# Will this change to a Trainium2 kernel pass its check?

The kernel runs 3 model parts in a row (ditl, mixerb, mamba370) on the 8 cores of one Trainium2 chip. It is written with Tile and Bass and kept as a source tree under src/, which a build step joins into one file. The check builds it, runs it in the instruction-level simulator with the race detector on, and compares the outputs with a reference. The source before the change passes.

## The change

~~~diff
--- a/src/common/memory_map.py
+++ b/src/common/memory_map.py
@@ -46,6 +46,8 @@
 _put("mod", [128, 48], F32, "norm1", "end")
 _put("stat1", [128, 4, 16], F32, "norm1", "norm1")
 _put("gated", [128, 2, 8], F32, "norm1", "end")
+_put("shift2", [128, 8], BF16, "proj", "proj")
+_put("b_up", [128, 4], F32, "proj", "ffn")
 _put("cen", [128, 8, 32], F32, "proj", "end")
 _put("sq", [128, 8, 32], BF16, "proj", "end")
 _put("root", [128, 32], F32, "proj", "end")
--- a/src/common/mlp.py
+++ b/src/common/mlp.py
@@ -3,15 +3,25 @@
 N = 256
 def up_gelu(prog, sec, w, tiles, hid, bias, banks, ready=None, free=()):
     nc, pe, act = prog.nc, prog.pe, prog.act
+    outs = [prog.banks.f32(banks[m])[:, 0:N] for m in range(hid.shape[1])]
+    last, done = len(tiles) - 1, {}
+    def step(m, k):
+        inst = nc.tensor.matmul(outs[m], w[:, k, m * 128 : (m + 1) * 128], tiles[k], start=k == 0, stop=k == last)
+        if k == last:
+            done[m] = pe.up(inst)
+    if ready:
+        for k in range(last + 1):
+            pe.after(ready[k])
+            for m in range(len(outs)):
+                pe.after(free[m] if k == 0 and m < len(free) else None)
+                step(m, k)
+    else:
+        for m in range(len(outs)):
+            for k in range(last + 1):
+                step(m, k)
     made = []
-    for m in range(hid.shape[1]):
-        out = prog.banks.f32(banks[m])[:, 0:N]
-        pe.after(free[m] if m < len(free) else None)
-        for k, tile in enumerate(tiles):
-            if ready and m == 0:
-                pe.after(ready[k])
-            inst = nc.tensor.matmul(out, w[:, k, m * 128 : (m + 1) * 128], tile, start=k == 0, stop=k == len(tiles) - 1)
-        act.after(pe.up(inst))
+    for m, out in enumerate(outs):
+        act.after(done[m])
         made.append(act.up(nc.scalar.activation(hid[:, m, :], out, ACTF.Gelu_apprx_tanh, bias=bias[:, m : m + 1])))
     sec.hold(pe, w)
     for i, pair in enumerate(sorted({b // 2 for b in banks})):
--- a/src/common/own_norm.py
+++ b/src/common/own_norm.py
@@ -1,5 +1,5 @@
 from concourse import mybir
-from src.common.elementwise import across, along
+from src.common.elementwise import across
 from src.common.norms import inverse_root
 ALU = mybir.AluOpType
 N = 32
@@ -21,16 +21,14 @@
     dve.after(m)
     m = dve.up(nc.vector.tensor_tensor(sq, cen, cen, ALU.mult))
     return total, squares, feature_sum(prog, sec, squares, [sq[:, f, :] for f in range(tiles)], m)
-def layer_norm(prog, sec, x, rounded, out, gain, bias, eps, banks, ready, ready_rounded):
+def plain_norm(prog, sec, x, rounded, out, eps, banks, ready, ready_rounded):
     nc, sb, dve = prog.nc, prog.sb, prog.dve
     tiles = x.shape[1]
     cen, root = sb("cen")[:, 0:tiles, :], sb("root")
     _, squares, m = _spread(prog, sec, x, rounded, banks, ready, ready_rounded)
     m = inverse_root(prog, root[:], squares, eps, m, scale=1.0 / (128 * tiles))
     dve.after(m)
-    dve.after(dve.up(nc.vector.tensor_tensor(cen, cen, across(root[:], tiles), ALU.mult)))
-    dve.after(dve.up(nc.vector.tensor_tensor(cen, cen, along(gain, N), ALU.mult)))
-    m = dve.up(nc.vector.tensor_tensor(out, cen, along(bias, N), ALU.add))
+    m = dve.up(nc.vector.tensor_tensor(out, cen, across(root[:], tiles), ALU.mult))
     sec.hold(prog.act, root)
     _hold(prog, sec, banks, sb("cen"), root)
     return m
--- a/src/ditl/ffn.py
+++ b/src/ditl/ffn.py
@@ -2,17 +2,17 @@
 from src.common import idle
 from src.common.mlp import down_parts, up_gelu
 from src.common.elementwise import along
-from src.ditl.config import B_UP, FT, OWN
+from src.ditl.config import FT, OWN
 ALU = mybir.AluOpType
 UP_BANKS, DOWN = (0, 1, 2, 3), ((4, (0, 1)), (5, (2, 3)), (6, (4, 5)), (7, (6, 7)))
 def up(prog, half):
     sb, h2, hid = prog.sb, prog.sb("h2_all_" + half), prog.sb("hid_" + half)
     with prog.section("ffn_up_" + half) as sec:
         idle.table(prog, "gelu")
-        up_gelu(prog, sec, sb("w_up"), [h2[:, :, ft, :] for ft in range(FT)], hid, sb("col_a")[:, B_UP : B_UP + 4], UP_BANKS)
+        up_gelu(prog, sec, sb("w_up"), [h2[:, :, ft, :] for ft in range(FT)], hid, sb("b_up")[:], UP_BANKS)
         if half == "a":
             idle.table(prog, "exp")
-        sec.hold(prog.act, hid, sb("col_a"))
+        sec.hold(prog.act, hid, sb("b_up"))
         sec.hold(prog.pe, h2)
 def down(prog, half):
     nc, sb, pool = prog.nc, prog.sb, prog.pool
--- /dev/null
+++ b/src/ditl/fold.py
@@ -0,0 +1,21 @@
+from concourse import mybir
+from src.ditl.config import B_UP, FT, SCALE2, SHIFT2
+from src.ditl.mod import view
+ALU = mybir.AluOpType
+BANK = 7
+def fold(prog):
+    nc, sb, pe, dve = prog.nc, prog.sb, prog.pe, prog.dve
+    w, shift, bias, mod = sb("w_up"), sb("shift2"), sb("b_up"), view(prog)
+    out = prog.banks.f32(BANK)[:, 0:4]
+    with prog.section("fold") as sec:
+        pe.after(dve.up(nc.vector.tensor_copy(shift[:], mod[:, SHIFT2, :])))
+        for m in range(4):
+            for ft in range(FT):
+                inst = nc.tensor.matmul(out[:, m : m + 1], w[:, ft, m * 128 : (m + 1) * 128], shift[:, ft : ft + 1], start=ft == 0, stop=ft == FT - 1)
+        dve.after(pe.up(inst))
+        m = dve.up(nc.vector.tensor_tensor(bias[:], out, sb("col_a")[:, B_UP : B_UP + 4], ALU.add))
+        sec.free(m, bias, shift, prog.banks.pair(BANK // 2))
+        for ft in range(FT):
+            m = dve.up(nc.vector.tensor_scalar(w[:, ft, :], w[:, ft, :], mod[:, SCALE2, ft : ft + 1], None, ALU.mult))
+        sec.free(m, w, sb("mod"), sb("col_a"))
+
--- a/src/ditl/norm2.py
+++ b/src/ditl/norm2.py
@@ -1,10 +1,8 @@
-from src.common.own_norm import layer_norm
-from src.ditl.config import EPS, SCALE2, SHIFT2
-from src.ditl.mod import view
+from src.common.own_norm import plain_norm
+from src.ditl.config import EPS
 BANKS = (2, 3)
 def normalize(prog, sec, half, rounded, ready):
-    sb, mod = prog.sb, view(prog)
-    h2 = sb("h2_" + half)
-    m = layer_norm(prog, sec, sb("x1_" + half)[:], sb("x1h_" + half)[:], h2[:], mod[:, SCALE2, :], mod[:, SHIFT2, :], EPS, BANKS, ready, rounded)
+    h2 = prog.sb("h2_" + half)
+    m = plain_norm(prog, sec, prog.sb("x1_" + half)[:], prog.sb("x1h_" + half)[:], h2[:], EPS, BANKS, ready, rounded)
     sec.free(m, h2)
 
--- a/src/ditl/plan.py
+++ b/src/ditl/plan.py
@@ -1,13 +1,13 @@
 from src.common import consts
-from src.ditl import attention, ffn, finish, mod, norm1, own, proj, qkv
+from src.ditl import attention, ffn, finish, fold, mod, norm1, own, proj, qkv
 def modulate(prog):
     mod.first(prog)
     prog.exchange.gather("mod_a", prog.sb("mod_mine_a"))
 def begin(prog):
     consts.columns(prog, "m", 7)
-    consts.columns(prog, "a", 7)
     mod.add_ones(prog)
     norm1.normalize(prog)
+    consts.columns(prog, "a", 7)
     qkv.project(prog)
 def attend(prog):
     attention.attend(prog)
@@ -20,6 +20,8 @@
     for half in "ba":
         proj.project(prog, half)
         prog.exchange.gather("h2_" + half, prog.sb("h2_" + half))
+        if half == "b":
+            fold.fold(prog)
 def feed_forward(prog):
     sb, exchange = prog.sb, prog.exchange
     ffn.up(prog, "b")
--- a/src/ditl/proj.py
+++ b/src/ditl/proj.py
@@ -26,11 +26,13 @@
             tiles = slice(4 * b, 4 * b + 4)
             att = prog.banks.f32(BANKS[b])[:, 0:128].rearrange("p (f t) -> p f t", f=4)
             dve.after(done[b])
-            m = dve.up(nc.vector.tensor_tensor(x1[:, tiles, :], att, along(mod[:, GATE1, tiles], OWN), ALU.mult))
-            dve.after(m)
-            m = dve.up(nc.vector.tensor_tensor(x1h[:, tiles, :], x1[:, tiles, :], sb("xoT")[:, tiles, own], ALU.add))
-            ready = dve.up(nc.vector.tensor_tensor(x1[:, tiles, :], x1[:, tiles, :], sb("xoT")[:, tiles, own], ALU.add))
+            dve.after(dve.up(nc.vector.tensor_tensor(x1[:, tiles, :], att, along(mod[:, GATE1, tiles], OWN), ALU.mult)))
+            rounded = dve.up(nc.vector.tensor_tensor(x1h[:, tiles, :], x1[:, tiles, :], sb("xoT")[:, tiles, own], ALU.add))
+        dve.after(rounded)
+        ready = dve.up(nc.vector.tensor_tensor(x1[:], x1[:], sb("xoT")[:, :, own], ALU.add))
         sec.free(ready, prog.banks.pair(0))
-        norm2.normalize(prog, sec, half, m, ready)
+        if half == "a":
+            idle.keep_warm(prog, sec, WARM_BANK, 5)
+        norm2.normalize(prog, sec, half, rounded, ready)
         idle.keep_warm(prog, sec, WARM_BANK, 2 if half == "b" else 4)
 
--- a/src/mixerb/token_mix.py
+++ b/src/mixerb/token_mix.py
@@ -8,8 +8,8 @@
     h, u, tu, td, bias = sb("ht"), sb("u"), sb(f"tu{block}"), sb(f"td{block}"), sb(f"b_t{block}")
     sec.hold(pe, h, tu, td, bias, u, every, sb("ident"))
     made = []
-    pe.after(free)
     for m in range(3):
+        pe.after(free if m == 2 else None)
         for j in range(2):
             for n in range(2):
                 nc.tensor.matmul(banks.wide(m, HALF)[:, n, :], tu[:, j, m * 128 : (m + 1) * 128], bias[:, n * HALF : (n + 1) * HALF],
--- a/src/mixerb/token_norm.py
+++ b/src/mixerb/token_norm.py
@@ -17,7 +17,7 @@
     nc, sb, pe, act, dve = prog.nc, prog.sb, prog.pe, prog.act, prog.dve
     st, h, xn, gain = sb("row_stats"), sb("ht"), sb("xn"), sb(f"g_t{block}")
     idle.table(prog, "gelu")
-    idle.keep_warm(prog, sec, WARM_ROWS, 8)
+    idle.keep_warm(prog, sec, WARM_ROWS, 6)
     x = [prog.banks.b16(b)[:, 0:D] for b in ROW_BANKS]
     turned = [pe.up(turn_tile(prog, prog.banks.b16(ROW_BANKS[j]), [every], j)) for j in range(2)]
     counted = columns(prog, sec)
~~~

## Review

The diff adds the tiles shift2 and b_up to src/common/memory_map.py, a new section fold, and moves the call consts.columns(prog, "a", 7). How does _put place tiles, and which neighbours may the two new tiles share bytes with?

~~~text
$ cat -n src/common/memory_map.py | sed -n '1,80p'
1	from concourse import mybir
2	ORDER = (
3	    "boot", "mod", "norm1", "qkv", "attn", "proj", "ffn", "fin",
4	    "tok0", "chan0", "sum0", "tok1", "chan1", "sum1",
5	    "min", "mixing", "mout", "msum", "end",
6	)
7	PHASE = {name: i for i, name in enumerate(ORDER)}
8	F32, BF16 = mybir.dt.float32, mybir.dt.bfloat16
9	SLAB = 212_000
10	BUFFERS = {}
11	_at = {"next": 0}
12	def _put(name, shape, dtype, born, dies, at=None):
13	    size = 4 if dtype == F32 else 2
14	    for d in shape[1:]:
15	        size *= d
16	    off = _at["next"] if at is None else at
17	    BUFFERS[name] = (off, shape, dtype, PHASE[born], PHASE[dies])
18	    _at["next"] = off + size + -size % 32
19	    return _at["next"]
20	_put("ident", [128, 128], BF16, "boot", "end", at=0)
21	_put("zeros", [128, 512], BF16, "boot", "end")
22	_put("steps", [128, 384], BF16, "boot", "end")
23	_put("mask3", [128, 384], BF16, "boot", "end")
24	_put("ones", [128, 128], BF16, "boot", "end")
25	_put("pick32", [128, 2, 32], F32, "boot", "boot")
26	_put("pick", [128, 2, 32], BF16, "boot", "end")
27	_put("b_v", [1, 128], BF16, "boot", "qkv")
28	_put("one", [1, 1], F32, "boot", "end")
29	_put("one_row", [1, 128], F32, "boot", "end")
30	_put("stat_row", [1, 2, 32], F32, "fin", "sum0")
31	_put("rms_row", [1, 1, 32], F32, "sum1", "sum1")
32	_put("ones_row", [1, 512], BF16, "boot", "end")
33	_put("vec_a", [22, 128], BF16, "boot", "attn")
34	_put("vec_m", [48, 128], BF16, "boot", "mod")
35	_put("vec_b", [78, 128], BF16, "boot", "attn")
36	_put("col_a", [128, 22], F32, "boot", "end")
37	_put("col_m", [128, 48], F32, "boot", "qkv")
38	_put("col_b", [128, 78], F32, "boot", "end")
39	_put("eps", [128, 2], F32, "boot", "end")
40	_put("heads", [128, 12], BF16, "boot", "end")
41	_put("skip", [128, 4], F32, "boot", "end")
42	_put("cond_in", [1, 128], BF16, "boot", "mod")
43	_put("cond", [128, 1], BF16, "mod", "mod")
44	_put("mod_mine_a", [128, 16], F32, "mod", "mod")
45	_put("mod_mine_b", [128, 32], F32, "mod", "mod")
46	_put("mod", [128, 48], F32, "norm1", "end")
47	_put("stat1", [128, 4, 16], F32, "norm1", "norm1")
48	_put("gated", [128, 2, 8], F32, "norm1", "end")
49	_put("cen", [128, 8, 32], F32, "proj", "end")
50	_put("sq", [128, 8, 32], BF16, "proj", "end")
51	_put("root", [128, 32], F32, "proj", "end")
52	_put("stat2", [128, 64], F32, "attn", "attn")
53	_put("w_mod_a", [128, 2048], BF16, "boot", "mod", at=11_776)
54	_put("w_mod_b", [128, 4096], BF16, "boot", "mod")
55	_put("w_q", [128, 8, 128], BF16, "boot", "qkv")
56	_put("w_k", [128, 8, 128], BF16, "boot", "qkv")
57	_put("w_v", [128, 8, 128], BF16, "boot", "qkv")
58	_put("w_o", [128, 8, 1024], BF16, "boot", "proj")
59	_put("w_up", [128, 8, 512], BF16, "boot", "ffn")
60	_put("w_dn", [128, 4, 1024], BF16, "boot", "sum0")
61	for _i in range(2):
62	    _put(f"g_t{_i}", [128, 768], BF16, "boot", "sum1")
63	    _put(f"b_t{_i}", [128, 768], BF16, "boot", "sum1")
64	    _put(f"tu{_i}", [128, 2, 384], BF16, "boot", "sum1")
65	    _put(f"td{_i}", [128, 3, 256], BF16, "boot", "sum1")
66	    _put(f"cu{_i}", [128, 6, 384], BF16, "boot", "sum1")
67	    _put(f"cd{_i}", [128, 3, 768], BF16, "boot", "sum1")
68	_put("w_in", [128, 8, 772], BF16, "boot", "min")
69	_put("w_om", [128, 2, 1024], BF16, "boot", "mout")
70	for _i in range(4):
71	    _x = _put(f"x{_i}", [128, 1024], BF16, "boot", "norm1", at=110_208 if _i == 0 else None)
72	_put("xh", [128, 4, 1024], BF16, "norm1", "norm1")
73	_put("hT", [128, 8, 512], BF16, "norm1", "qkv")
74	_put("qT", [128, 512], BF16, "qkv", "attn")
75	_put("kT", [128, 512], BF16, "qkv", "attn")
76	_put("val", [128, 4, 128], BF16, "qkv", "attn")
77	for _i in range(4):
78	    _put(f"prob{_i}", [128, 512], BF16, "attn", "attn")
79	for _i in range(4):
80	    _put(f"probT{_i}", [128, 4, 128], BF16, "attn", "attn")
~~~

Placement is sequential: stat2 ended at 10048 before the change, and the two new 32-byte slots (16 bytes padded) move it to 10112, below w_mod_a at 11776, so no overlap there. Open hazards: the order and bank of the columns call for a, bank 7 in fold, w_up overwritten after matmuls, release counts. Which lines touch w_up, col_a, mod or columns?

~~~text
$ grep -rnE 'w_up|col_a|vec_a|columns\(|sb\("mod"\)|h2_all|up_gelu|layer_norm|keep_warm\(|WARM_BANK|B_UP|SCALE2|WARM_ROWS' src
src/ditl/norm1.py:6:WARM_BANK, WARM = 4, {0: 4, 2: 2}
src/ditl/norm1.py:36:        idle.keep_warm(prog, sec, WARM_BANK, 6)
src/ditl/norm1.py:43:                idle.keep_warm(prog, sec, WARM_BANK, WARM[j])
src/ditl/proj.py:8:BANKS, WARM_BANK = (0, 1), 5
src/ditl/proj.py:16:        sec.hold(dve, sb("mod"), sb("xoT"), x1, x1h)
src/ditl/proj.py:35:        idle.keep_warm(prog, sec, WARM_BANK, 2 if half == "b" else 4)
src/ditl/config.py:6:B_Q, B_K, B_O, B_UP, B_DN = 0, 1, 2, 10, 14
src/ditl/config.py:7:SHIFT1, SCALE1, GATE1, SHIFT2, SCALE2, GATE2 = range(6)
src/ditl/norm2.py:1:from src.common.own_norm import layer_norm
src/ditl/norm2.py:2:from src.ditl.config import EPS, SCALE2, SHIFT2
src/ditl/norm2.py:8:    m = layer_norm(prog, sec, sb("x1_" + half)[:], sb("x1h_" + half)[:], h2[:], mod[:, SCALE2, :], mod[:, SHIFT2, :], EPS, BANKS, ready, rounded)
src/ditl/plan.py:7:    consts.columns(prog, "m", 7)
src/ditl/plan.py:8:    consts.columns(prog, "a", 7)
src/ditl/mod.py:33:    out = sb("mod")[:, first : first + every.shape[2]]
src/ditl/mod.py:36:    sec.free(m, every, sb("col_m"), sb("mod"))
src/ditl/mod.py:51:    return prog.sb("mod")[:].rearrange("p (c t) -> p c t", c=6)
src/ditl/own.py:21:    mod, col, xoT, gated = view(prog), sb("col_a"), sb("xoT"), sb("gated")
src/ditl/own.py:27:        sec.free(m, sb("mod"), col, xoT, gated)
src/ditl/finish.py:22:        sec.free(m, y0, x1, sb("mod"), sb("cen"))
src/ditl/ffn.py:3:from src.common.mlp import down_parts, up_gelu
src/ditl/ffn.py:5:from src.ditl.config import B_UP, FT, OWN
src/ditl/ffn.py:9:    sb, h2, hid = prog.sb, prog.sb("h2_all_" + half), prog.sb("hid_" + half)
src/ditl/ffn.py:12:        up_gelu(prog, sec, sb("w_up"), [h2[:, :, ft, :] for ft in range(FT)], hid, sb("col_a")[:, B_UP : B_UP + 4], UP_BANKS)
src/ditl/ffn.py:15:        sec.hold(prog.act, hid, sb("col_a"))
src/ditl/loads.py:3:from src.ditl.config import B_DN, B_K, B_O, B_Q, B_UP
src/ditl/loads.py:6:    names = (("b_q", B_Q, 1), ("b_k", B_K, 1), ("b_o", B_O, 8), ("b_up", B_UP, 4), ("b_down", B_DN, 8))
src/ditl/loads.py:11:        (sb("vec_a"), vector_rows(sb("vec_a"), [(ins["ditl_" + name], row, n) for name, row, n in names])),
src/ditl/loads.py:29:    return [(mod, parts)] + [matrix(sb(name), ins["ditl_" + key][:, :], run=1024) for name, key in (("w_o", "w_o"), ("w_up", "w_up"), ("w_dn", "w_down"))]
src/ditl/loads.py:32:    out = {"ditl_" + n: (None, cores) for n in ("cond", "w_q", "w_k", "w_v", "w_up")}
src/ditl/qkv.py:7:WARM_BANK = 5
src/ditl/qkv.py:12:    hT, mod, col = sb("hT"), view(prog), sb("col_a")
src/ditl/qkv.py:30:        idle.keep_warm(prog, sec, WARM_BANK, 6)
src/ditl/qkv.py:43:        sec.free(m, sb("kT"), sb("mod"), col, banks.pair(K_BANK // 2))
src/ditl/qkv.py:46:        sec.free(m, sb("qT"), sb("mod"), col, banks.pair(Q_BANK // 2))
src/mixerb/sums.py:6:from src.mixerb.config import B_DN, FT, OWN, ROW_BANKS, SUM_BANK, WARM_BANK
src/mixerb/sums.py:18:            idle.keep_warm(prog, sec, WARM_BANK, 12)
src/mixerb/config.py:6:G_C, B_C, B_UP, B_DN, B_TU = (0, 12), (6, 18), (24, 27), (30, 36), (42, 45)
src/mixerb/config.py:11:WARM_ROWS = 0
src/mixerb/config.py:12:WARM_BANK = 4
src/mixerb/channel_norm.py:4:from src.mixerb.config import B_C, B_TD, EPS, FT, G_C, HALF, MEAN, RSTD, SHIFT, TURN_BANKS, VAR, WARM_BANK, X1_PAIRS
(70 lines in all)
~~~

The list of 70 lines was cut at 40; it shows vec_a rows loaded in src/ditl/loads.py, col_a read in qkv.py, own.py and ffn.py. Also open are the hold and free semantics, keep_warm bank sharing and columns. Where in src/common are these functions and classes defined?

~~~text
$ grep -rnE '^ *(def|class) (after|up|hold|free|section|columns|keep_warm|pair|table|gather|__call__|__getitem__|f32|turn_tile|_.*)\b|^class |import .*(layer_norm|up_gelu|plain_norm|token_mix|along)|up_gelu\(|layer_norm\(' src/common
src/common/idle.py:2:def table(prog, name):
src/common/idle.py:4:def keep_warm(prog, sec, bank, n):
src/common/arena.py:4:def _bytes(shape, dtype):
src/common/arena.py:16:class Arena:
src/common/arena.py:17:    def __init__(self, nc):
src/common/arena.py:26:    def __getitem__(self, name):
src/common/banks.py:4:class Banks:
src/common/banks.py:5:    def __init__(self, nc):
src/common/banks.py:7:    def pair(self, i):
src/common/banks.py:9:    def f32(self, bank):
src/common/stream.py:2:class Queue:
src/common/stream.py:3:    def __init__(self, tc, name, engine):
src/common/stream.py:8:class Stream:
src/common/stream.py:9:    def __init__(self, prog):
src/common/lanes.py:3:class Lane:
src/common/lanes.py:4:    def __init__(self, tc, name, engine):
src/common/lanes.py:7:    def up(self, inst):
src/common/lanes.py:11:    def after(self, *marks):
src/common/lanes.py:15:class Section:
src/common/lanes.py:16:    def __init__(self, prog, name):
src/common/lanes.py:18:    def __enter__(self):
src/common/lanes.py:24:    def free(self, mark, *tensors):
src/common/lanes.py:26:    def hold(self, lane, *tensors):
src/common/lanes.py:30:    def __exit__(self, kind, value, trace):
src/common/mlp.py:4:def up_gelu(prog, sec, w, tiles, hid, bias, banks, ready=None, free=()):
src/common/memory_map.py:12:def _put(name, shape, dtype, born, dies, at=None):
src/common/consts.py:37:def columns(prog, name, bank, table=None):
src/common/exchange.py:11:class Exchange:
src/common/exchange.py:12:    def __init__(self, prog):
src/common/exchange.py:20:    def _send(self, name, mine, **pattern):
src/common/exchange.py:24:    def gather(self, name, mine):
src/common/program.py:9:class Program:
src/common/program.py:10:    def __init__(self, tc, ins, outs):
src/common/program.py:20:    def section(self, name):
src/common/store.py:1:def turn_tile(prog, bank, parts, j):
src/common/own_norm.py:2:from src.common.elementwise import across, along
src/common/own_norm.py:13:def _spread(prog, sec, x, rounded, banks, ready, ready_rounded):
src/common/own_norm.py:24:def layer_norm(prog, sec, x, rounded, out, gain, bias, eps, banks, ready, ready_rounded):
src/common/own_norm.py:52:def _hold(prog, sec, banks, *work):
~~~

Which lines in src/mixerb call up_gelu, layer_norm, the token mix and norm entry points, and with which ready and free arguments?

~~~text
$ grep -rnE 'up_gelu|layer_norm|token_mix|token_norm|ROW_BANKS|WARM_ROWS|free=|_BANKS? ?=|BANKS =|own_norm|\bfree\b' src/mixerb
src/mixerb/sums.py:6:from src.mixerb.config import B_DN, FT, OWN, ROW_BANKS, SUM_BANK, WARM_BANK
src/mixerb/sums.py:20:        sec.free(m, x1, parts, sb("pick"), sb("ident"))
src/mixerb/sums.py:23:        sec.free(m, out, prog.banks.pair(SUM_BANK // 2), sb("col_b"))
src/mixerb/sums.py:27:        turn_rows(prog, sec, [prog.sb("y1_all")], rows, ROW_BANKS, (prog.act, prog.dve))
src/mixerb/config.py:9:ROW_BANKS, STAT_BANK, X1_PAIRS, TURN_BANKS = (6, 7), 5, (3, 0), (2, 3)
src/mixerb/config.py:10:ENTER_BANKS = (0, 3)
src/mixerb/config.py:11:WARM_ROWS = 0
src/mixerb/config.py:12:WARM_BANK = 4
src/mixerb/config.py:13:UP_BANKS, SUM_BANK = (4, 5, 6), 2
src/mixerb/plan.py:1:from src.mixerb import channel_mix, channel_norm, sums, token_mix, token_norm
src/mixerb/plan.py:4:        ready, counted, read = token_norm.normalize(prog, sec, block, every)
src/mixerb/plan.py:5:        mixed = token_mix.mix(prog, sec, block, every, ready, counted, read)
src/mixerb/plan.py:13:    token_norm.stats(prog, block, x)
src/mixerb/channel_mix.py:2:from src.common.mlp import down_parts, up_gelu
src/mixerb/channel_mix.py:8:    made = up_gelu(prog, sec, sb(f"cu{block}"), [hc[:, ft, :] for ft in range(FT)], hid, bias, UP_BANKS, ready, (None, None, copied[0]))
src/mixerb/channel_mix.py:9:    down_parts(prog, sec, sb(f"cd{block}"), hid, sb(f"partm{block}"), made, DOWN, free=(copied[0], copied[1], None, made[0]))
src/mixerb/token_norm.py:3:from src.common.own_norm import layer_stats
src/mixerb/token_norm.py:5:from src.mixerb.config import ENTER_BANKS, EPS, FT, ROW_BANKS, STAT_BANK, WARM_ROWS
src/mixerb/token_norm.py:13:        sec.free(mean, row, x)
src/mixerb/token_norm.py:14:        sec.free(root, row)
src/mixerb/token_norm.py:20:    idle.keep_warm(prog, sec, WARM_ROWS, 8)
src/mixerb/token_norm.py:21:    x = [prog.banks.b16(b)[:, 0:D] for b in ROW_BANKS]
src/mixerb/token_norm.py:22:    turned = [pe.up(turn_tile(prog, prog.banks.b16(ROW_BANKS[j]), [every], j)) for j in range(2)]
src/mixerb/token_norm.py:24:    idle.keep_warm(prog, sec, WARM_ROWS, 2)
src/mixerb/token_mix.py:5:def mix(prog, sec, block, every, ready, free, read):
src/mixerb/token_mix.py:11:    pe.after(free)
~~~

The mixers' channel_mix.py line 8 calls up_gelu with ready and with frees (None, None, copied[0]) over banks 4, 5, 6, so banks 4 and 5 now start after ready[0] alone. Who reads bank 5 or 4 in channel_norm.py, and in which order are ready marks made?

~~~text
$ cat -n src/mixerb/channel_norm.py | sed -n '1,75p'
1	from concourse import mybir
2	from src.common import idle
3	from src.common.norms import inverse_root, root_and_shift, stats_from
4	from src.mixerb.config import B_C, B_TD, EPS, FT, G_C, HALF, MEAN, RSTD, SHIFT, TURN_BANKS, VAR, WARM_BANK, X1_PAIRS
5	ALU, ACTF = mybir.AluOpType, mybir.ActivationFunctionType
6	def normalize(prog, sec, block, mixed):
7	    nc, sb, banks = prog.nc, prog.sb, prog.banks
8	    pe, act, dve = prog.pe, prog.act, prog.dve
9	    x1, xc, hc, st, col = sb("x1m"), sb("xc"), sb("hc"), sb("stat3"), sb("col_b")
10	    wide = [banks.wide(p, HALF) for p in X1_PAIRS]
11	    halves = lambda t, j: t[:, j, :].rearrange("p (n f) -> p n f", n=2)
12	    stats = []
13	    for j in range(2):
14	        dve.after(mixed[j])
15	        stats.append(stats_from(prog, [wide[j][:, 0, :], wide[j][:, 1, :]], st[:, j, :]))
16	        if j == 0:
17	            s = st[:, 0, :]
18	            root = inverse_root(prog, s[:, RSTD : RSTD + 1], s[:, VAR : VAR + 1], EPS, stats[0])
19	    shift = root_and_shift(prog, st[:, 1, :], EPS)
20	    dve.after(root)
21	    normed = [dve.up(nc.vector.tensor_scalar(halves(xc, 0), wide[0], s[:, MEAN : MEAN + 1], s[:, RSTD : RSTD + 1], ALU.subtract, ALU.mult))]
22	    td_bias = [col[:, B_TD[block] + j : B_TD[block] + j + 1] for j in range(2)]
23	    copied = [dve.up(nc.vector.tensor_scalar(halves(x1, 0), wide[0], td_bias[0], None, ALU.add))]
24	    s = st[:, 1, :]
25	    act.after(shift)
26	    normed.append(act.up(nc.scalar.activation(halves(xc, 1), wide[1], ACTF.Identity, bias=s[:, SHIFT : SHIFT + 1], scale=s[:, RSTD : RSTD + 1])))
27	    idle.table(prog, "gelu")
28	    idle.keep_warm(prog, sec, WARM_BANK, 14)
29	    for j in range(2):
30	        pe.after(normed[j])
31	        for ft in range(FT):
32	            c = ft % 3 * 256 + j * 128
33	            inst = nc.tensor.transpose(banks.b16(TURN_BANKS[ft // 3])[:, c : c + 128], xc[:, j, ft * 128 : (ft + 1) * 128], sb("ident")[:])
34	            if ft == 2:
35	                half = pe.up(inst)
36	        whole = pe.up(inst)
37	    made = []
38	    for ft in range(FT):
39	        src = banks.b16(TURN_BANKS[ft // 3])[:, ft % 3 * 256 : (ft % 3 + 1) * 256]
40	        gain, bias = col[:, G_C[block] + ft : G_C[block] + ft + 1], col[:, B_C[block] + ft : B_C[block] + ft + 1]
41	        dve.after(half if ft == 0 else whole if ft == 3 else None)
42	        made.append(dve.up(nc.vector.tensor_scalar(hc[:, ft, :], src, gain, bias, ALU.mult, ALU.add)))
43	    dve.after(normed[1])
44	    copied.append(dve.up(nc.vector.tensor_scalar(halves(x1, 1), wide[1], td_bias[1], None, ALU.add)))
45	    sec.hold(pe, xc, sb("ident"))
46	    sec.hold(dve, xc, hc, col, x1, st, *banks.pairs)
47	    sec.hold(act, xc, st, sb("eps"), *banks.pairs)
48	    return made, copied
~~~

The same lines show copied, the marks of the two DVE writes of x1 (lines 23 and 44), and the holds of all bank pairs for DVE and ACT (lines 46 and 47). The token mix now waits for its free mark only at m == 2. What do src/mixerb/token_norm.py and its stat columns do, and what marks do they return as ready, counted and read?

~~~text
$ cat -n src/mixerb/token_norm.py | sed -n '1,70p'
1	from concourse import mybir
2	from src.common import idle
3	from src.common.own_norm import layer_stats
4	from src.common.store import turn_tile
5	from src.mixerb.config import ENTER_BANKS, EPS, FT, ROW_BANKS, STAT_BANK, WARM_ROWS
6	ALU, ACTF = mybir.AluOpType, mybir.ActivationFunctionType
7	D = FT * 128
8	MEAN, RSTD, SHIFT = 0, 2, 4
9	def stats(prog, block, x):
10	    row = prog.sb("stat_row")
11	    with prog.section(f"enter{block}") as sec:
12	        mean, root = layer_stats(prog, sec, x[:, 0:FT, :], row[:], EPS, ENTER_BANKS)
13	        sec.free(mean, row, x)
14	        sec.free(root, row)
15	        sec.hold(prog.pe, x)
16	def normalize(prog, sec, block, every):
17	    nc, sb, pe, act, dve = prog.nc, prog.sb, prog.pe, prog.act, prog.dve
18	    st, h, xn, gain = sb("row_stats"), sb("ht"), sb("xn"), sb(f"g_t{block}")
19	    idle.table(prog, "gelu")
20	    idle.keep_warm(prog, sec, WARM_ROWS, 8)
21	    x = [prog.banks.b16(b)[:, 0:D] for b in ROW_BANKS]
22	    turned = [pe.up(turn_tile(prog, prog.banks.b16(ROW_BANKS[j]), [every], j)) for j in range(2)]
23	    counted = columns(prog, sec)
24	    idle.keep_warm(prog, sec, WARM_ROWS, 2)
25	    dve.after(counted)
26	    shifted = dve.up(nc.vector.scalar_tensor_tensor(st[:, SHIFT : SHIFT + 2], st[:, MEAN : MEAN + 2], -1.0, st[:, RSTD : RSTD + 2], ALU.mult, ALU.mult))
27	    dve.after(turned[0])
28	    m = dve.up(nc.vector.tensor_scalar(h[:, 0, :], x[0], st[:, MEAN : MEAN + 1], st[:, RSTD : RSTD + 1], ALU.subtract, ALU.mult))
29	    act.after(shifted, turned[1])
30	    on_act = act.up(nc.scalar.activation(xn[:], x[1], ACTF.Identity, bias=st[:, SHIFT + 1 : SHIFT + 2], scale=st[:, RSTD + 1 : RSTD + 2]))
31	    dve.after(m)
32	    ready = [dve.up(nc.vector.tensor_tensor(h[:, 0, :], h[:, 0, :], gain[:], ALU.mult))]
33	    dve.after(on_act)
34	    ready.append(dve.up(nc.vector.tensor_tensor(h[:, 1, :], xn[:], gain[:], ALU.mult)))
35	    sec.hold(pe, every, sb("ident"))
36	    sec.hold(act, xn, st)
37	    sec.hold(dve, xn, st, h, gain)
38	    return ready, counted, (m, on_act)
39	def columns(prog, sec):
40	    nc, sb, pe, dve = prog.nc, prog.sb, prog.pe, prog.dve
41	    out, row = prog.banks.f32(STAT_BANK), sb("stat_all")
42	    for w in range(2):
43	        line = row[:, w].rearrange("p r t -> p (r t)")
44	        for j in range(2):
45	            inst = nc.tensor.matmul(out[:, 2 * w + j : 2 * w + j + 1], line[:, j * 128 : (j + 1) * 128], sb("one")[:], start=True, stop=True)
46	    m = pe.up(inst)
47	    sec.hold(pe, row, sb("one"))
48	    dve.after(m)
49	    return dve.up(nc.vector.tensor_copy(sb("row_stats")[:, 0:4], out[:, 0:4]))
~~~

One open point on this side is the banks that the token mix writes at m 0, 1 and 2 and the engine order behind them. What does src/mixerb/token_mix.py do before and after the moved wait, and which banks does it read or copy?

~~~text
$ cat -n src/mixerb/token_mix.py | sed -n '1,60p'
1	from concourse import mybir
2	from src.common import idle
3	from src.mixerb.config import B_TU, HALF, X1_PAIRS
4	ACTF = mybir.ActivationFunctionType
5	def mix(prog, sec, block, every, ready, free, read):
6	    nc, sb, banks = prog.nc, prog.sb, prog.banks
7	    pe, act = prog.pe, prog.act
8	    h, u, tu, td, bias = sb("ht"), sb("u"), sb(f"tu{block}"), sb(f"td{block}"), sb(f"b_t{block}")
9	    sec.hold(pe, h, tu, td, bias, u, every, sb("ident"))
10	    made = []
11	    pe.after(free)
12	    for m in range(3):
13	        for j in range(2):
14	            for n in range(2):
15	                nc.tensor.matmul(banks.wide(m, HALF)[:, n, :], tu[:, j, m * 128 : (m + 1) * 128], bias[:, n * HALF : (n + 1) * HALF],
16	                                 start=j == 0, stop=False)
17	    pe.after(*read)
18	    residual(prog, every, 0)
19	    for m in range(3):
20	        for j in range(2):
21	            pe.after(ready[j] if m == 0 else None)
22	            for n in range(2):
23	                inst = nc.tensor.matmul(banks.wide(m, HALF)[:, n, :], tu[:, j, m * 128 : (m + 1) * 128], h[:, j, n * HALF : (n + 1) * HALF],
24	                                        start=False, stop=j == 1)
25	        act.after(pe.up(inst))
26	        b = B_TU[block] + m
27	        made.append(act.up(nc.scalar.activation(u[:, m, :].rearrange("p (n f) -> p n f", n=2), banks.wide(m, HALF), ACTF.Gelu_apprx_tanh,
28	                                                bias=sb("col_b")[:, b : b + 1])))
29	    idle.table(prog, "exp")
30	    sec.hold(act, sb("col_b"), u)
31	    pe.after(made[0])
32	    residual(prog, every, 1)
33	    parts = [(j, n, banks.wide(X1_PAIRS[j], HALF)[:, n, :]) for j in range(2) for n in range(2)]
34	    mixed = []
35	    for m in range(3):
36	        pe.after(made[m])
37	        for j, n, out in parts:
38	            inst = nc.tensor.matmul(out, td[:, m, j * 128 : (j + 1) * 128], u[:, m, n * HALF : (n + 1) * HALF], start=False, stop=m == 2,
39	                                    skip_group_check=True)
40	            if m == 2 and n == 1:
41	                mixed.append(pe.up(inst))
42	    return mixed
43	def residual(prog, every, j):
44	    for n in range(2):
45	        out = prog.banks.wide(X1_PAIRS[j], HALF)[:, n, :]
46	        for ft in range(3):
47	            for q in range(4):
48	                prog.nc.tensor.matmul(out[32 * q : 32 * q + 32, ft * 128 : (ft + 1) * 128], every[:, 4 * j + q, 3 * n + ft, :], prog.sb("ident")[:],
49	                                      start=ft == 0, stop=False, skip_group_check=True)
~~~

The mark copied[0] (channel_norm.py line 23) precedes made[0] (line 42) on DVE, so up_gelu cannot block there; token_mix.py line 36 waits for ACT's reads through made[2]. Fold now rests on sections. How do after, up, hold and free in lanes.py order the first and last accesses of a tile across sections?

~~~text
$ cat -n src/common/lanes.py | sed -n '1,60p'
1	from concourse import mybir
2	ENGINES = ("pe", "act", "dve", "pool")
3	class Lane:
4	    def __init__(self, tc, name, engine):
5	        self.name, self.eng, self.n = name, engine, 0
6	        self.sem = tc.alloc_semaphore("lane_" + name)
7	    def up(self, inst):
8	        inst.then_inc(self.sem, 1)
9	        self.n += 1
10	        return (self, self.n)
11	    def after(self, *marks):
12	        for m in marks:
13	            if m is not None:
14	                self.eng.wait_ge(m[0].sem, m[1])
15	class Section:
16	    def __init__(self, prog, name):
17	        self.prog, self.name, self.done, self.held = prog, name, {}, []
18	    def __enter__(self):
19	        for lane in self.prog.lanes:
20	            lane.n = 0
21	        self.guard = self.prog.tc.tile_critical(name=self.name, done=self.done)
22	        self.guard.__enter__()
23	        return self
24	    def free(self, mark, *tensors):
25	        self.done.setdefault((mark[0].sem, mark[1]), []).extend(t[:] for t in tensors)
26	    def hold(self, lane, *tensors):
27	        self.held.append((lane, tensors))
28	    def loaded(self, sem, count, *tensors):
29	        self.done.setdefault((sem, count), []).extend(t[:] for t in tensors)
30	    def __exit__(self, kind, value, trace):
31	        if kind is None:
32	            for lane, tensors in [h for h in self.held if h[0].n]:
33	                self.free((lane, lane.n), *tensors)
34	            for lane in self.prog.lanes:
35	                if lane.n:
36	                    self.done.setdefault((lane.sem, lane.n), [])
37	        return self.guard.__exit__(kind, value, trace)
38	def make_lanes(tc):
39	    nc = tc.nc
40	    return [Lane(tc, n, e) for n, e in zip(ENGINES, (nc.tensor, nc.scalar, nc.vector, nc.gpsimd))]
~~~

Section passes done to tile_critical, and hold releases at a lane's last count; fold frees bias, shift and pair 3 at the sum and w, mod, col_a at its last DVE count. Open: when w_up's load is issued, and how tiles are born and die. Which lines issue loads, allocate tiles or set phases?

~~~text
$ grep -rnE 'loaded\(|stream\.|\.phase|PHASE|BUFFERS|add_tile|alloc|dma_start|release|wide\(self|def pair|self\.pairs|plan\.[a-z_]+\(|^def (modulate|begin|attend|finish|feed_forward|project|keep_warm|columns)|loads\.' src
src/ditl/proj.py:9:def project(prog, half):
src/ditl/plan.py:3:def modulate(prog):
src/ditl/plan.py:6:def begin(prog):
src/ditl/plan.py:12:def attend(prog):
src/ditl/plan.py:19:def project(prog):
src/ditl/plan.py:23:def feed_forward(prog):
src/ditl/mod.py:6:def project(prog, sec, part, free=None):
src/ditl/finish.py:9:def finish(prog, half):
src/ditl/attention.py:7:def attend(prog):
src/ditl/qkv.py:9:def project(prog):
src/main.py:6:    return ditl_loads.spec() | mixerb_loads.spec() | mamba_loads.spec()
src/mixerb/token_norm.py:39:def columns(prog, sec):
src/schedule.py:18:        prog.stream.run("loads_vectors", ditl_loads.vectors(prog), "act")
src/schedule.py:19:        prog.stream.run("loads_first", ditl_loads.first(prog))
src/schedule.py:29:        prog.stream.run("loads_block0", mixerb_loads.block(prog, 0), after=sb("h2_all_b"))
src/schedule.py:56:    vectors = vector_rows(vec, mixerb_loads.vectors(prog.ins)) + mamba_loads.vectors(prog, vec)
src/schedule.py:57:    prog.stream.run("loads_ditl", ditl_loads.rest(prog) + [(vec, vectors)])
src/schedule.py:61:    loads = ditl_loads.sliced(prog, consts.dram(prog.nc)) + [(vec, mamba_loads.own_taps(prog, vec))]
src/schedule.py:62:    prog.stream.run("loads_own", loads, "pool")
src/schedule.py:65:    loads = mixerb_loads.block(prog, 1) + mamba_loads.all_of(prog) + mamba_loads.own_values(prog)
src/schedule.py:66:    prog.stream.run("loads_later", loads, after=prog.sb("y0_all_b"))
src/common/idle.py:4:def keep_warm(prog, sec, bank, n):
src/common/arena.py:2:from src.common.memory_map import BUFFERS, SLAB
src/common/arena.py:10:    spans = [(off, off + _bytes(shape, dtype), born, dies, name) for name, (off, shape, dtype, born, dies) in BUFFERS.items()]
src/common/arena.py:21:        self.slab = nc.alloc_sbuf_tensor("arena", [128, SLAB + 32], mybir.dt.uint8)
src/common/arena.py:23:            name: nc.alloc_sbuf_tensor_at(name, list(shape), dtype, offset=base + off)
src/common/arena.py:24:            for name, (off, shape, dtype, _, _) in BUFFERS.items()
src/common/banks.py:6:        self.pairs = [nc.alloc_psum_tensor(f"pair{i}", [128, 2 * WORDS], F32) for i in range(4)]
src/common/banks.py:7:    def pair(self, i):
src/common/banks.py:8:        return self.pairs[i]
src/common/banks.py:10:        return self.pairs[bank // 2][:, bank % 2 * WORDS : (bank % 2 + 1) * WORDS]
src/common/banks.py:13:    def wide(self, i, cols):
src/common/banks.py:14:        return self.pairs[i][:].rearrange("p (b c) -> p b c", b=2)[:, :, :cols]
src/common/stream.py:5:        self.sems = [tc.alloc_semaphore(f"stream_{name}{i}") for i in range(RING[name])]
src/common/stream.py:6:        self.paced = tc.alloc_semaphore(f"paced_{name}")
src/common/stream.py:25:                    q.engine.dma_start(dst, src).then_inc(q.sems[i], 16)
src/common/lanes.py:6:        self.sem = tc.alloc_semaphore("lane_" + name)
src/common/lanes.py:28:    def loaded(self, sem, count, *tensors):
src/common/memory_map.py:7:PHASE = {name: i for i, name in enumerate(ORDER)}
src/common/memory_map.py:10:BUFFERS = {}
(54 lines in all)
~~~

The previous lines left open what a critical section does with the tiles that its instructions touch. Where in lib/concourse is tile_critical defined, and which lines treat done and its entry waits?

~~~text
$ grep -rnE 'tile_critical|done=|\bdone\b.*(tile|sem|wait|release)|critical.*(raise|assert|error)' lib/concourse
(library or docs, not printed)
~~~

schedule.py line 57 starts ditl's remaining loads and lines 18 and 19 the first ones; banks.py line 14 makes wide(m) pair m. For tile_critical, grep pointed to lib/concourse/tile_rust.pyi line 849, its signature. What does that stub say of entry waits and of the done table, which decide fold's in-place rewrite of w_up?

~~~text
$ cat -n lib/concourse/tile_rust.pyi | sed -n '845,924p'
(library or docs, not printed)
~~~

The program order around fold is still open: the moment at which ditl's load of w_up is issued relative to plan's project. What order does src/schedule.py set, and which loads wait on a tile?

~~~text
$ cat -n src/schedule.py | sed -n '1,70p'
1	from src.common import consts
2	from src.common.loading import vector_rows
3	from src.common.program import Program
4	from src.ditl import ffn, finish
5	from src.ditl import loads as ditl_loads
6	from src.ditl import plan as ditl
7	from src.mamba370 import loads as mamba_loads
8	from src.mamba370 import plan as mamba
9	from src.mamba370 import setup as mamba_setup
10	from src.mixerb import loads as mixerb_loads
11	from src.mixerb import plan as mixer
12	from src.mixerb import sums as mixer_sums
13	def run(tc, ins, outs):
14	    prog = Program(tc, ins, outs)
15	    with tc.manual_schedule(), prog.exchange.open() as handle:
16	        prog.exchange.attach(handle)
17	        sb, exchange = prog.sb, prog.exchange
18	        prog.stream.run("loads_vectors", ditl_loads.vectors(prog), "act")
19	        prog.stream.run("loads_first", ditl_loads.first(prog))
20	        consts.first(prog)
21	        ditl.modulate(prog)
22	        load_own(prog)
23	        load_ditl(prog)
24	        ditl.begin(prog)
25	        ditl.attend(prog)
26	        consts.later(prog)
27	        ditl.project(prog)
28	        consts.columns(prog, "b", 7)
29	        prog.stream.run("loads_block0", mixerb_loads.block(prog, 0), after=sb("h2_all_b"))
30	        ditl.feed_forward(prog)
31	        mixer.share_stats(prog, 0, sb("y0_b"))
32	        exchange.let_pass("y0_all_b")
33	        exchange.gather("y0_rest", sb("y0_b")[:, 6:8, :])
34	        load_later(prog)
35	        mixer.mix(prog, 0, sb("y0_all_b"))
36	        ffn.down(prog, "a")
37	        mixer.add(prog, 0, "x2", sb("x2_own"))
38	        mixer.share_stats(prog, 1, sb("x2_own"))
39	        exchange.let_pass("x2_all")
40	        exchange.scatter("part_a", sb("part_a"))
41	        finish.store(prog, "b")
42	        mamba_setup.diagonals(prog)
43	        mixer.mix(prog, 1, sb("x2_all"))
44	        finish.finish(prog, "a")
45	        mixer.add(prog, 1, "y1", sb("y1"))
46	        mamba.share_stats(prog)
47	        exchange.let_pass("y1_all")
48	        exchange.gather("y0_a", sb("y0_a"))
49	        mamba_setup.fold_gain(prog)
50	        mamba.run(prog)
51	        mixer_sums.store(prog)
52	        finish.store(prog, "a")
53	        mamba.finish(prog)
54	def load_ditl(prog):
55	    vec = prog.sb("vec_b")
56	    vectors = vector_rows(vec, mixerb_loads.vectors(prog.ins)) + mamba_loads.vectors(prog, vec)
57	    prog.stream.run("loads_ditl", ditl_loads.rest(prog) + [(vec, vectors)])
58	def load_own(prog):
59	    vec = prog.sb("vec_b")
60	    prog.read_rank("pool")
61	    loads = ditl_loads.sliced(prog, consts.dram(prog.nc)) + [(vec, mamba_loads.own_taps(prog, vec))]
62	    prog.stream.run("loads_own", loads, "pool")
63	def load_later(prog):
64	    prog.read_rank("sp")
65	    loads = mixerb_loads.block(prog, 1) + mamba_loads.all_of(prog) + mamba_loads.own_values(prog)
66	    prog.stream.run("loads_later", loads, after=prog.sb("y0_all_b"))
~~~

schedule.py lines 23 to 30 place the issue of ditl's remaining loads before attend, project and feed_forward. The stub gave only the signature with done, so tile_critical's entry waits stay unread. Open too: the bodies of proj.py, own_norm.py, consts.py, idle.py and memory_map.py past line 80. Does the changed kernel pass?

## Verdict

1. The change moves scale and shift of norm2 into w_up and b_up, reorders up_gelu, delays a token-mix wait and moves the columns call for a.
2. Memory: stat2 ended at 10048; two padded 32-byte slots give 10112, below w_mod_a at 11776. Closed up to memory_map.py line 80.
3. up_gelu: previously m = 1 and 2 started after every ready mark; now after ready[0]. Bank 6 waits for copied[0] (channel_norm.py line 23, ahead of made[0] at line 42 on DVE), so no block. Banks 4 and 5 were last read by ACT, and PE waited for made[2] (token_mix.py lines 27 and 36). Closed.
4. Token mix: wide(m) is pair m (banks.py line 14). counted guards bank 5, in pair 2 (token_norm.py line 49); the new wait precedes m == 2. Banks 6 and 7 keep the read wait. Closed within the section; likely fine across sections.
5. fold, the weightiest risk: the DVE rewrite of w_up follows a wait for the last matmul, and free releases w_up at the last DVE count; the bias uses the unscaled weights. Later readers rely on tile_critical, whose entry waits were not read: open, likely sound. The load is issued earlier (schedule.py lines 23 and 27).
6. Also open: rounding of scaled BF16 weights, the column move and the keep_warm bodies; none shows a fault in the printed lines.

Forecast: passes.

## The check

~~~text
tile_stack_ditl_mixerb_mamba370.py: 50 modules, 1780 lines
Relative error of output 0 in the simulator: 2.351e-03
Relative error of output 1 in the simulator: 5.204e-03
Relative error of output 2 in the simulator: 6.760e-03
1 passed
~~~

## What the pass rests on

The changed kernel passed, with relative errors 2.351e-03, 5.204e-03 and 6.760e-03, so the rounding left open earlier is harmless at the check. The sections' entry waits stay unread. Does the run fail when DVE in src/ditl/fold.py no longer waits for the last matmul before reading bank 7 and rewriting w_up?

In src/ditl/fold.py the line dve.after(pe.up(inst)) is the one wait of DVE on PE that the section's code writes. It orders the sum into b_up after the matmuls' writes of bank 7, and the in-place scaling of w_up after the matmuls' reads of w_up. With the increment kept and the wait gone, DVE can read bank 7 and overwrite w_up while PE still works on both, so the race detector should likely report a data race, on pair3 first.

~~~diff
--- a/src/ditl/fold.py
+++ b/src/ditl/fold.py
@@ -12,7 +12,7 @@
         for m in range(4):
             for ft in range(FT):
                 inst = nc.tensor.matmul(out[:, m : m + 1], w[:, ft, m * 128 : (m + 1) * 128], shift[:, ft : ft + 1], start=ft == 0, stop=ft == FT - 1)
-        dve.after(pe.up(inst))
+        pe.up(inst)
         m = dve.up(nc.vector.tensor_tensor(bias[:], out, sb("col_a")[:, B_UP : B_UP + 4], ALU.add))
         sec.free(m, bias, shift, prog.banks.pair(BANK // 2))
         for ft in range(FT):
~~~

Data race: the build likely succeeds, and the race detector then likely raises RaceCondition in the section fold, between DVE's read of pair3 and PE's matmul writes there, or on w_up between PE's reads and DVE's rewrite.

~~~text
tile_stack_ditl_mixerb_mamba370.py: 50 modules, 1780 lines
E   concourse.bass_interp.WorkerRaceCondition: Worker process crashed during simulation: 1 (exit code 1), 3 (exit code 1), 4 (exit code 1), 5 (exit code 1), 6 (exit code 1), 7 (exit code 1), 8 (exit code 1)
E   Worker 1 raised bass_rust.PsumBankConflict: PSUM bank conflict (core 0): DVE READ(pair3) and the earlier PE WRITE(pair3) both use PSUM bank 7, partitions 0-31, and nothing orders them: the earlier instruction is PE instruction #321 and engine DVE is only synchronized with PE instructions through #317. Two engines may not access one 2048-byte PSUM bank within the same 32-partition quadrant at the same time, reads included and whether or not their bytes overlap (here partitions 0-127 on PE and 0-127 on DVE): the bank is one single-ported RAM per partition and the hardware does not arbitrate. On trn2 the NEFF runs to completion and NRT reports TRAINIUM_NC_ERROR_TYPE_PSUM_COLLISION (NRT_EXEC_COMPLETED_WITH_ERR, code 1004), a colliding read can return corrupted data and a colliding Activation or DVE write is mostly dropped; measured for every pairing of a PE write, an Activation read or write and a DVE read or write in one block, clean across quadrants and across banks. Order the two with a semaphore wait, or put them on different banks. (neuron-cc's scheduler fences such pairs, in a 
E   Prior Instruction I-1021 :  PE Matmult out=[dt.float32@pair3_set+512:[[1024, 128], [1, 1]]] in=[dt.bfloat16@timed_kernel/shift2_123_set+1:[[8, 128], [1, 1]], dt.bfloat16@timed_kernel/w_up_135_set+512:[[4096, 128], [1, 128]]] start_tensor_calc=False stop_tensor_calc=False tile_size=(128, 128) tile_position=(0, 0)  layer=timed_kernel
E   Current Instruction I-1052 : DVE TensorTensor out=[dt.float32@timed_kernel/b_up_124_set:[[4, 128], [1, 4]]] in=[dt.float32@pair3_set+512:[[1024, 128], [1, 4]], dt.float32@timed_kernel/col_a_110_set+10:[[22, 128], [1, 4]]] op=AluOpType.add  update:S[lane_dve]++1 layer=timed_kernel
E   Prior WRITE AP: PhysicalAccessPattern(ap=[[1024, 128], [1, 1]], offset=512, dtype=dt.float32, dynamic_ap_info=None, memref='pair3', memsetref='pair3_set', shape_register=None, bass_ap=None)
E   Current READ AP: PhysicalAccessPattern(ap=[[1024, 128], [1, 4]], offset=512, dtype=dt.float32, dynamic_ap_info=None, memref='pair3', memsetref='pair3_set', shape_register=None, bass_ap=None)
E   Prior Instruction Traceback:
E     File "test_sim_stack_ditl_mixerb_mamba370.py", line 1161, in test_tile_stack_ditl_mixerb_mamba370
E       _rtest()
E     File "test_sim_stack_ditl_mixerb_mamba370.py", line 867, in test_tile_stack_ditl_mixerb_mamba370
E       _ret = tile_stack_ditl_mixerb_mamba370_kernel(tc, ins, outs)
E     File "src/main.py:8, in tile_stack_ditl_mixerb_mamba370_kernel
E       schedule__run(tc, ins, outs)
E     File "src/schedule.py:27, in schedule__run
E       ditl_plan__project(prog)
E     File "src/ditl/plan.py:24, in ditl_plan__project
E       ditl_fold__fold(prog)
E     File "src/ditl/fold.py:14, in ditl_fold__fold
E       inst = nc.tensor.matmul(out[:, m : m + 1], w[:, ft, m * 128 : (m + 1) * 128], shift[:, ft : ft + 1], start=ft == 0, stop=ft == ditl_config__FT - 1)
E   Current Instruction Traceback:
E     File "test_sim_stack_ditl_mixerb_mamba370.py", line 1161, in test_tile_stack_ditl_mixerb_mamba370
E       _rtest()
E     File "test_sim_stack_ditl_mixerb_mamba370.py", line 867, in test_tile_stack_ditl_mixerb_mamba370
E       _ret = tile_stack_ditl_mixerb_mamba370_kernel(tc, ins, outs)
E     File "src/main.py:8, in tile_stack_ditl_mixerb_mamba370_kernel
E       schedule__run(tc, ins, outs)
E     File "src/schedule.py:27, in schedule__run
E       ditl_plan__project(prog)
E     File "src/ditl/plan.py:24, in ditl_plan__project
E       ditl_fold__fold(prog)
E     File "src/ditl/fold.py:16, in ditl_fold__fold
E       m = dve.up(nc.vector.tensor_tensor(bias[:], out, sb("col_a")[:, ditl_config__B_UP : ditl_config__B_UP + 4], ditl_fold__ALU.add))
E   (The other workers' errors are in this exception's `raised`, and on stderr.)
1 failed
~~~

## Why

In src/ditl/fold.py, PE multiplies w_up by shift2 into bank 7, and `dve.after(pe.up(inst))` makes DVE wait on lane_pe before it adds bank 7 and col_a into b_up and then scales w_up in place. The changed kernel passed with that wait. Without it, worker 1 raised PsumBankConflict: nothing ordered line 16's read of pair3 after line 14's matmul write. That failure does not isolate the w_up rewrite, and no run isolates the new up_gelu order or the moved token-mix wait.

The try's forecast named the place, pair3 in fold, but called the failure a data race; the message calls it a PSUM bank conflict.

In the versions that passed, columns in src/mixerb/token_norm.py, and fold where present, had DVE wait for PE's count before reading the matmul results; the version without fold's wait failed.

Read before the verdict: src/common/memory_map.py:1-80, src/mixerb/channel_norm.py:1-75, src/mixerb/token_norm.py:1-70, src/mixerb/token_mix.py:1-60, src/common/lanes.py:1-60, lib/concourse/tile_rust.pyi:845-924, src/schedule.py:1-70.
